# Will this change to a Trainium2 kernel pass its check?

The kernel runs 3 model parts in a row (swinl, fnetl, tinyllama) on the 8 cores of one Trainium2 chip. It is written with Tile and Bass and kept as a source tree under src/, which a build step joins into one file. The check builds it, runs it in the instruction-level simulator with the race detector on, and compares the outputs with a reference. The source before the change passes.

## The change

~~~diff
--- a/src/common/stream.py
+++ b/src/common/stream.py
@@ -1,5 +1,5 @@
 RING = 3
-HEAD = 8
+HEAD = 11
 PIECE = 4096
 class Stream:
     def __init__(self, k):
--- a/src/schedule.py
+++ b/src/schedule.py
@@ -36,7 +36,7 @@
         k.stream.add(loads)
     nc.scalar.preload_act_table(ACT.Exp)
     swinl_loads.small(k)
-    k.stream.until("w_v")
+    k.stream.until("w_v2")
     k.rank = nc.sync.partition_id()
     swinl_loads.small_late(k)
     consts.first(k)
@@ -54,7 +54,7 @@
     tiny_loads.small(k)
     k.stream.until("cos_d0")
     consts.windows(k)
-    k.exchange.send("x_got", t["x_got"][:], t["xw"][:], k.at["x0"], k.at["x1"], k.at["w_v"], rearrange="R (S b) h f -> S (R b) h f")
+    k.exchange.send("x_got", t["x_got"][:], t["xw"][:], k.at["x0"], k.at["x1"], k.at["w_v2"], rearrange="R (S b) h f -> S (R b) h f")
     fnetl_loads.tables(k)
     k.at["y0_zero"] = k.pool.mark(nc.gpsimd.memset(t["y0"][:], 0.0))
     down.pad(k)
@@ -65,14 +65,14 @@
     k.rank_act = nc.scalar.partition_id()
     k.stream.until("sin_d0", k.at["mix_got2_sent"])
     oproj.begin(k)
+    tables.spread(k, (2, 3, 5, 6))
     mix.transpose(k, 0, 7)
+    ln_in.more_columns(k)
     mix.transpose(k, 1, 4)
     oproj.add(k, 0)
     mix.transpose(k, 2, 5)
     oproj.add(k, 1)
     oproj.add(k, 2)
-    ln_in.more_columns(k)
-    tables.spread(k, (2, 3, 5, 6))
     k.pe.wait(k.at["w_up1"])
     warm(k, 4, 7, hot(k))
     ln_mid.normalize(k)
--- a/src/swinl/attention.py
+++ b/src/swinl/attention.py
@@ -3,12 +3,11 @@
 from src.common.types import ACT, AX, BF16, OP
 from src.swinl import mix, qkv
 from src.swinl.config import SCORES, SUMS, TRANSPOSED, VW
-def scores(k, p):
+def bias(k, p):
     nc, t = k.nc, k.t
-    b0 = SCORES[p % 3]
+    b0, m = SCORES[p % 2], p // 2
     k.take(b0, b0 + 1)
-    m = (2 * p) // 4
-    k.pe.wait(k.at["flip"], *k.at[f"qk{m}"], k.at["vtab"])
+    k.pe.wait(k.at["flip"], k.at[f"vtab{m}"])
     out = k.arena.bank(b0, 2).rearrange("p (j s c) -> p j s c", j=2, s=2)
     for j in range(2):
         i = 32 * ((2 * p + j) % 4)
@@ -16,30 +15,39 @@
         for c in range(4):
             over = bass.AP(v.tensor, v.offset + 32 * (3 - c), [v.ap[0], [128, 2], [1, 256]])
             nc.tensor.matmul(out[32 * c : 32 * c + 32, j], lhsT=t["flip"][i : i + 32, :], rhs=over, start=True, stop=False, skip_group_check=True)
+def dots(k, p):
+    nc, t = k.nc, k.t
+    m = p // 2
+    k.pe.wait(k.at[f"q{m}"], k.at[f"k{m}"])
+    out = k.arena.bank(SCORES[p % 2], 2).rearrange("p (j s c) -> p j s c", j=2, s=2)
     for j in range(2):
         i = 32 * ((2 * p + j) % 4)
         for slot in range(2):
             q = t["qT"][i : i + 32, m, 128 * (1 - slot) : 128 * (2 - slot)]
             inst = nc.tensor.matmul(out[:, j, slot], lhsT=q, rhs=t["kT"][i : i + 32, m, :], start=False, stop=True, skip_group_check=True)
     k.at[f"s{p}"] = k.pe.mark(inst)
+def scores(k, p):
+    bias(k, p)
+    dots(k, p)
 def row_max(k, p):
     nc, t = k.nc, k.t
-    s = k.arena.bank(SCORES[p % 3], 2).rearrange("p (j c) -> p j c", c=256)
+    s = k.arena.bank(SCORES[p % 2], 2).rearrange("p (j c) -> p j c", c=256)
     k.dve.wait(k.at[f"s{p}"])
     k.at[f"mx{p}"] = k.dve.mark(nc.vector.tensor_reduce(out=t["mx"][:, p, :], in_=s, axis=AX.X, op=OP.max, negate=True))
-def exp(k, p):
+def exp(k, p, part=(0, 1, 2, 3)):
     nc, t = k.nc, k.t
-    b0 = SCORES[p % 3]
+    b0 = SCORES[p % 2]
     s = k.arena.bank(b0, 2).rearrange("p (j c) -> p j c", c=256)
     k.act.wait(k.at[f"mx{p}"], *([k.at[f"tr{p - 2}_1"]] if p > 1 else []))
-    for j in range(4):
+    for j in part:
         inst = nc.scalar.activation(t["p"][:, p % 2, j, :], s[:, j, :], ACT.Exp, bias=t["mx"][:, p, j : j + 1])
         if j % 2:
             k.at[f"p{p}_{j // 2}"] = k.act.mark(inst)
-    k.give([k.at[f"p{p}_1"]], b0, b0 + 1)
+    if 3 in part:
+        k.give([k.at[f"p{p}_1"]], b0, b0 + 1)
 def transpose(k, p, j):
-    nc, t, bank = k.nc, k.t, TRANSPOSED[p]
-    if j == 0:
+    nc, t, bank = k.nc, k.t, TRANSPOSED[p][j]
+    if j == 0 or bank != TRANSPOSED[p][0]:
         k.take(bank)
     out = k.arena.bank(bank, dtype=BF16).rearrange("p (j c) -> p j c", c=128)
     k.pe.wait(k.at[f"p{p}_{j}"])
@@ -47,78 +55,93 @@
         for slot in range(2):
             inst = nc.tensor.transpose(out[:, 4 * j + 2 * kt + slot, :], t["p"][:, p % 2, 2 * j + slot, 128 * kt : 128 * kt + 128], t["ident"][:])
     k.at[f"tr{p}_{j}"] = k.pe.mark(inst)
-def copy_out(k, p, lane):
-    bank = TRANSPOSED[p]
-    lane.wait(k.at[f"tr{p}_1"], *([k.at[f"av{p - 2}"]] if p > 1 else []))
-    k.at[f"pT{p}"] = copy(k, lane, k.t["pT"][:, p % 2], k.arena.bank(bank, dtype=BF16).rearrange("p (j c) -> p j c", c=128))
-    k.give([k.at[f"pT{p}"]], bank)
+def copy_out(k, p, *lanes):
+    done, n = [], 8 // len(lanes)
+    for j, lane in enumerate(lanes):
+        bank, part = TRANSPOSED[p][j], slice(n * j, n * j + n)
+        lane.wait(k.at[f"tr{p}_{j if len(lanes) > 1 else 1}"], *([k.at[f"av{p - 4}"]] if p > 3 else []))
+        done.append(copy(k, lane, k.t["pT"][:, p % 4, part], k.arena.bank(bank, dtype=BF16).rearrange("p (j c) -> p j c", c=128)[:, part]))
+        k.give(done[-1:], bank)
+    k.at[f"pT{p}"] = done
 def values(k, p):
     nc, t = k.nc, k.t
     m = p // 2
     if p % 2 == 0:
         k.take(SUMS[m])
-    k.pe.wait(k.at["v0"], k.at["v1"], k.at["v_ones"], k.at[f"pT{p}"])
+    k.pe.wait(k.at[f"v{m}"], k.at["v_ones"])
     out = k.arena.bank(SUMS[m])[:, : 8 * VW].rearrange("p (s h c) -> p s h c", s=2, c=VW)
     for j in range(2):
         h = 2 * p + j
+        k.pe.wait(k.at[f"pT{p}"][j if len(k.at[f"pT{p}"]) > 1 else 0])
         for slot in range(2):
             for kt in range(2):
-                inst = nc.tensor.matmul(out[:, slot, h % 4, :], lhsT=t["pT"][:, p % 2, 4 * j + 2 * kt + slot, :], rhs=t["v"][:, kt, h, :], start=kt == 0, stop=kt == 1)
+                inst = nc.tensor.matmul(out[:, slot, h % 4, :], lhsT=t["pT"][:, p % 4, 4 * j + 2 * kt + slot, :], rhs=t["v"][:, kt, h, :], start=kt == 0, stop=kt == 1)
     k.at[f"av{p}"] = k.pe.mark(inst)
 def run(k):
-    qkv.qk(k, 0, 4, 5)
-    qkv.qk_out(k, 0, 4, 5)
-    qkv.qk(k, 1, 6, 7)
-    qkv.qk_out(k, 1, 6, 7)
-    scores(k, 0)
-    scores(k, 1)
-    scores(k, 2)
-    qkv.v_matmuls(k, 0, 4)
-    qkv.v_matmuls(k, 1, 5)
+    dve, act = k.dve, k.act
+    qkv.q(k, 0, 4)
+    qkv.q_out(k, 0, 4, dve)
+    qkv.keys(k, 0, 5)
+    qkv.keys_out(k, 0, 5)
+    bias(k, 0)
+    bias(k, 1)
+    dots(k, 0)
+    dots(k, 1)
     row_max(k, 0)
     row_max(k, 1)
     exp(k, 0)
-    qkv.v_out(k, 0, 4)
-    qkv.v_out(k, 1, 5)
+    qkv.v(k, 0, 6)
+    qkv.q(k, 1, 4)
+    qkv.keys(k, 1, 7)
+    qkv.q_out(k, 1, 4, dve)
+    qkv.v_out(k, 0, 6, dve)
+    qkv.keys_out(k, 1, 7)
+    scores(k, 2)
+    row_max(k, 2)
     exp(k, 1)
-    row_max(k, 2)
     transpose(k, 0, 0)
     transpose(k, 0, 1)
+    copy_out(k, 0, dve)
+    qkv.q(k, 2, 7)
+    exp(k, 2)
+    qkv.q_out(k, 2, 7, act)
     scores(k, 3)
-    qkv.qk(k, 2, 5, 5)
-    exp(k, 2)
-    copy_out(k, 0, k.dve)
-    qkv.qk_out(k, 2, 5, 5)
     row_max(k, 3)
     transpose(k, 1, 0)
     transpose(k, 1, 1)
+    copy_out(k, 1, dve)
+    qkv.keys(k, 2, 6)
+    qkv.keys_out(k, 2, 6)
     scores(k, 4)
-    values(k, 0)
+    row_max(k, 4)
     exp(k, 3)
-    copy_out(k, 1, k.dve)
-    row_max(k, 4)
-    values(k, 1)
+    qkv.v(k, 1, 7)
     transpose(k, 2, 0)
     transpose(k, 2, 1)
+    copy_out(k, 2, dve)
+    qkv.v_out(k, 1, 7, act)
     scores(k, 5)
-    mix.divide(k, 0)
-    copy_out(k, 2, k.act)
+    row_max(k, 5)
     exp(k, 4)
-    row_max(k, 5)
-    values(k, 2)
+    values(k, 0)
+    values(k, 1)
     transpose(k, 3, 0)
     transpose(k, 3, 1)
-    copy_out(k, 3, k.dve)
-    values(k, 3)
+    copy_out(k, 3, dve)
+    mix.divide(k, 0)
+    qkv.v(k, 2, 7)
+    qkv.v_out(k, 2, 7, act)
     exp(k, 5)
     transpose(k, 4, 0)
     transpose(k, 4, 1)
-    copy_out(k, 4, k.dve)
-    mix.divide(k, 1)
+    copy_out(k, 4, dve)
     transpose(k, 5, 0)
     transpose(k, 5, 1)
+    copy_out(k, 5, dve, act)
+    values(k, 2)
+    values(k, 3)
+    mix.divide(k, 1)
     values(k, 4)
-    copy_out(k, 5, k.dve)
     values(k, 5)
     mix.divide(k, 2)
 
--- a/src/swinl/config.py
+++ b/src/swinl/config.py
@@ -6,5 +6,5 @@
 COLS = {"g_a": 0, "b_a": 6, "g_m": 12, "b_m": 18, "b_up": 24}
 ROWS = {"b_q": 48, "b_k": 51}
 COL = {**COLS, **ROWS, "b_qs": 54}
-SCORES, TRANSPOSED, SUMS = (0, 2, 6), (4, 4, 4, 4, 0, 4), (5, 5, 2)
+SCORES, TRANSPOSED, SUMS = (0, 2), ((4, 4), (5, 5), (4, 4), (5, 5), (4, 4), (5, 1)), (6, 6, 0)
 
--- a/src/swinl/ln_in.py
+++ b/src/swinl/ln_in.py
@@ -23,9 +23,10 @@
     x, xn, ready = t["xw"], t["xn"], []
     for i in range(2):
         m = norm.stats(k, t["st1"][:, i, :], [x[:, i, :384], x[:, i, 384:]], k.at[f"x{i}"])
+        if i:
+            shifted = norm.shift(k, t["mv1"][:, 0, :], ready[0])
         ready.append(norm.finish(k, t["st1"][:, i, :], t["mv1"][:, i, :], EPS, m))
-    m = norm.shift(k, t["mv1"][:, 0, :], ready[0])
-    k.act.wait(m, ready[0], k.at["x0"])
+    k.act.wait(shifted, ready[0], k.at["x0"])
     k.at["xn0"] = k.act.mark(nc.scalar.activation(xn[:, 0, :], x[:, 0, :], ACT.Identity, bias=t["mv1"][:, 0, 2:3], scale=t["mv1"][:, 0, 1:2]))
     k.dve.wait(ready[1])
     k.at["xn1"] = k.dve.mark(nc.vector.tensor_scalar(out=xn[:, 1, :], in0=x[:, 1, :], scalar1=t["mv1"][:, 1, 0:1], scalar2=t["mv1"][:, 1, 1:2], op0=OP.subtract, op1=OP.mult))
--- a/src/swinl/loads.py
+++ b/src/swinl/loads.py
@@ -8,8 +8,10 @@
     t, ins = k.t, k.ins
     x = ins["swinl_x"]
     out = [(f"x{i}", t["xw"][:, i, :], x[128 * i : 128 * i + 128, :]) for i in range(2)]
-    out += [(n, t[n][:], runs(ins["swinl_" + n])) for n in ("w_q", "w_k")]
-    out += [("w_v", t["w_v"][:], runs(ins["swinl_w_v"])), ("w_o", t["w_o"][:], tiled(ins["swinl_w_o"]))]
+    for n, m in ("q0", "k0", "v0", "q1", "k1", "q2", "k2", "v1", "v2"):
+        c = slice(128 * int(m), 128 * int(m) + 128)
+        out.append((f"w_{n}{m}", t["w_" + n][:, :, c], runs(ins["swinl_w_" + n])[:, :, c]))
+    out.append(("w_o", t["w_o"][:], tiled(ins["swinl_w_o"])))
     return out + [("w_up1", t["w_up1"][:], runs(ins["swinl_w_up"])), ("w_dn1", t["w_dn1"][:], runs(ins["swinl_w_down"]))]
 def small(k):
     t, ins = k.t, k.ins
@@ -18,8 +20,10 @@
     rows.append((t["b_v"][:], ins["swinl_b_v"][:].unsqueeze(0)))
     k.at["colb_in"] = k.act_side.load([cols["g_a"], cols["b_a"]] + rows)
     pb = ins["swinl_pos_bias"][:, :]
-    table = lambda i: bass.AP(pb.tensor, pb.offset + 2047 * i + 768, [[1, 32], [4 * 2047, 3], [1, 480]])
-    k.at["vtab"] = k.act_side.load([(t["vtab"][32 * i : 32 * i + 32, :, :], table(i)) for i in range(4)])
+    for name, lo, n in (("vtab0", 0, 1), ("vtab1", 1, 2)):
+        table = lambda i: bass.AP(pb.tensor, pb.offset + 2047 * (4 * lo + i) + 768, [[1, 32], [4 * 2047, n], [1, 480]])
+        k.at[name] = k.act_side.load([(t["vtab"][32 * i : 32 * i + 32, lo : lo + n, :], table(i)) for i in range(4)])
+    k.at["vtab2"] = k.at["vtab1"]
     k.late_cols = [cols[n] for n in ("g_m", "b_m", "b_up")]
 def small_late(k):
     t, ins = k.t, k.ins
--- a/src/swinl/plan.py
+++ b/src/swinl/plan.py
@@ -25,7 +25,7 @@
     ("qT", "w_l3", 6144, [128, 3, 256], BF16),
     ("kT", "w_l3", 7680, [128, 3, 256], BF16),
     ("v", "w_l3", 9216, [128, 2, 12, 33], BF16),
-    ("pT", "w_l3", 10816, [128, 2, 8, 128], BF16),
+    ("pT", "w_l3", 25088, [128, 4, 8, 128], BF16),
     ("mix", "w_l3", 14912, [128, 3, 2, 128], BF16),
     ("mix_got", "w_l3", 17984, [128, 3, 2, 128], BF16),
     ("mixT", "w_l3", 19520, [128, 2, 3, 4, 32], BF16),
--- a/src/swinl/qkv.py
+++ b/src/swinl/qkv.py
@@ -10,36 +10,41 @@
         k.pe.wait(k.at[f"hT{kt}"])
         inst = nc.tensor.matmul(out, lhsT=t[w][:, kt, 128 * m : 128 * m + 128], rhs=t["hT"][:, kt, :], start=i == 0, stop=i == 5)
     return k.pe.mark(inst)
-def qk(k, m, bank_q, bank_k):
-    k.take(bank_q, bank_k)
-    k.at[f"q_mm{m}"] = project(k, "w_q", m, k.arena.bank(bank_q)[:, :256], k.at["w_q"])
-    k.at[f"k_mm{m}"] = project(k, "w_k", m, k.arena.bank(bank_k)[:, 256:], k.at["w_k"])
-def qk_out(k, m, bank_q, bank_k):
+def q(k, m, bank):
+    k.take(bank)
+    k.at[f"q_mm{m}"] = project(k, "w_q", m, k.arena.bank(bank)[:, :256], k.at[f"w_q{m}"])
+def q_out(k, m, bank, lane):
     nc, t = k.nc, k.t
-    one = bank_k == bank_q
-    pq, pk = k.arena.bank(bank_q)[:, :256], k.arena.bank(bank_k)[:, 256:]
+    pq = k.arena.bank(bank)[:, :256]
+    lane.wait(k.at[f"q_mm{m}"], k.at["cols_in"])
+    if lane is k.act:
+        inst = nc.scalar.activation(t["qT"][:, m, :], pq, ACT.Identity, bias=col(k, "b_qs", m), scale=SCALE)
+    else:
+        inst = nc.vector.tensor_scalar(out=t["qT"][:, m, :], in0=pq, scalar1=col(k, "b_q", m), scalar2=SCALE, op0=OP.add, op1=OP.mult)
+    k.at[f"q{m}"] = lane.mark(inst)
+    k.give([k.at[f"q{m}"]], bank)
+def keys(k, m, bank):
+    k.take(bank)
+    k.at[f"k_mm{m}"] = project(k, "w_k", m, k.arena.bank(bank)[:, :256], k.at[f"w_k{m}"])
+def keys_out(k, m, bank):
+    nc, t = k.nc, k.t
     k.act.wait(k.at[f"k_mm{m}"], k.at["cols_in"])
-    if one:
-        dq = k.act.mark(nc.scalar.activation(t["qT"][:, m, :], pq, ACT.Identity, bias=col(k, "b_qs", m), scale=SCALE))
-    else:
-        k.dve.wait(k.at[f"q_mm{m}"], k.at["cols_in"])
-        dq = k.dve.mark(nc.vector.tensor_scalar(out=t["qT"][:, m, :], in0=pq, scalar1=col(k, "b_q", m), scalar2=SCALE, op0=OP.add, op1=OP.mult))
-    dk = k.act.mark(nc.scalar.activation(t["kT"][:, m, :], pk, ACT.Identity, bias=col(k, "b_k", m)))
-    k.give([dq], bank_q)
-    k.give([dk], bank_k)
-    k.at[f"qk{m}"] = (dq, dk)
-def v_matmuls(k, i, bank):
+    k.at[f"k{m}"] = k.act.mark(nc.scalar.activation(t["kT"][:, m, :], k.arena.bank(bank)[:, :256], ACT.Identity, bias=col(k, "b_k", m)))
+    k.give([k.at[f"k{m}"]], bank)
+def v(k, m, bank):
     nc, t = k.nc, k.t
     k.take(bank)
-    out = k.arena.bank(bank)[:, :384]
-    k.pe.wait(k.at["w_v"], k.at["colb_in"], k.at["ones"])
-    nc.tensor.matmul(out, lhsT=t["ones"][:], rhs=t["b_v"][:], start=True, stop=False)
+    out = k.arena.bank(bank)[:, :256].rearrange("p (i c) -> p i c", i=2)
+    k.pe.wait(k.at[f"w_v{m}"], k.at["colb_in"], k.at["ones"])
+    c = slice(128 * m, 128 * m + 128)
+    nc.tensor.matmul(out, lhsT=t["ones"][:], rhs=t["b_v"][:, c].unsqueeze(1).to_broadcast([1, 2, 128]), start=True, stop=False, skip_group_check=True)
     for kt in range(6):
-        inst = nc.tensor.matmul(out, lhsT=t["hT"][:, kt, 128 * i : 128 * i + 128], rhs=t["w_v"][:, kt, :], start=False, stop=kt == 5)
-    k.at[f"v_mm{i}"] = k.pe.mark(inst)
-def v_out(k, i, bank):
-    k.dve.wait(k.at[f"v_mm{i}"])
-    src = k.arena.bank(bank)[:, :384].rearrange("p (h c) -> p h c", c=32)
-    k.at[f"v{i}"] = copy(k, k.dve, k.t["v"][:, i, :, :32], src)
-    k.give([k.at[f"v{i}"]], bank)
+        for i in range(2):
+            inst = nc.tensor.matmul(out[:, i, :], lhsT=t["hT"][:, kt, 128 * i : 128 * i + 128], rhs=t["w_v"][:, kt, c], start=False, stop=kt == 5, skip_group_check=True)
+    k.at[f"v_mm{m}"] = k.pe.mark(inst)
+def v_out(k, m, bank, lane):
+    lane.wait(k.at[f"v_mm{m}"])
+    src = k.arena.bank(bank)[:, :256].rearrange("p (i h c) -> p i h c", i=2, c=32)
+    k.at[f"v{m}"] = copy(k, lane, k.t["v"][:, :, 4 * m : 4 * m + 4, :32], src)
+    k.give([k.at[f"v{m}"]], bank)
 
~~~

## Review

The diff moves tile pT in src/swinl/plan.py from w_l3 offset 10816 to 25088 with four slots instead of two. Which tiles are placed in the region w_l3, and at which offsets?

~~~text
$ grep -rnE 'w_l3|"pT"|2[0-9]{4}, \[|3[0-9]{4}, \[' src
src/swinl/plan.py:23:    ("xn", "w_l3", 0, [128, 2, 768], BF16),
src/swinl/plan.py:24:    ("hT", "w_l3", 3072, [128, 6, 256], BF16),
src/swinl/plan.py:25:    ("qT", "w_l3", 6144, [128, 3, 256], BF16),
src/swinl/plan.py:26:    ("kT", "w_l3", 7680, [128, 3, 256], BF16),
src/swinl/plan.py:27:    ("v", "w_l3", 9216, [128, 2, 12, 33], BF16),
src/swinl/plan.py:28:    ("pT", "w_l3", 10816, [128, 2, 8, 128], BF16),
src/swinl/plan.py:29:    ("mix", "w_l3", 14912, [128, 3, 2, 128], BF16),
src/swinl/plan.py:30:    ("mix_got", "w_l3", 17984, [128, 3, 2, 128], BF16),
src/swinl/plan.py:31:    ("mixT", "w_l3", 19520, [128, 2, 3, 4, 32], BF16),
src/swinl/plan.py:32:    ("x_got", "w_l3", 21056, [128, 2, 768], BF16),
src/swinl/plan.py:33:    ("b_v", "w_l3", 24128, [1, 384], BF16),
src/swinl/plan.py:40:    ("h2cg", "w_l3", 45056, [128, 8, 6, 48], BF16),
src/swinl/plan.py:41:    ("hidc", "w_l3", 49664, [128, 3, 3, 128], BF16),
src/swinl/plan.py:42:    ("partc", "w_l3", 51968, [128, 3, 768], BF16),
src/swinl/plan.py:43:    ("redc", "w_l3", 56576, [128, 3, 768], BF16),
src/swinl/plan.py:44:    ("h2eg", "w_l3", 61184, [128, 8, 6, 32], BF16),
src/swinl/plan.py:45:    ("hide", "w_l3", 64256, [128, 3, 2, 128], BF16),
src/swinl/plan.py:46:    ("parte", "w_l3", 65792, [128, 2, 768], BF16),
src/swinl/attention.py:53:    k.at[f"pT{p}"] = copy(k, lane, k.t["pT"][:, p % 2], k.arena.bank(bank, dtype=BF16).rearrange("p (j c) -> p j c", c=128))
src/swinl/attention.py:66:                inst = nc.tensor.matmul(out[:, slot, h % 4, :], lhsT=t["pT"][:, p % 2, 4 * j + 2 * kt + slot, :], rhs=t["v"][:, kt, h, :], start=kt == 0, stop=kt == 1)
src/common/arena.py:9:    "w_l3": 69632,
src/common/consts.py:13:    ("diff", "w_in", 23872, [128, 128], F32),
src/tinyllama/plan.py:3:    ("w_gate", "w_l3", 0, [128, 16, 704], BF16),
src/tinyllama/plan.py:4:    ("w_up3", "w_l3", 22528, [128, 16, 704], BF16),
src/tinyllama/plan.py:5:    ("w_dn3", "w_l3", 45056, [128, 6, 2048], BF16),
src/tinyllama/plan.py:11:    ("gated", "w_dft", 22272, [128, 704], F32),
src/tinyllama/plan.py:12:    ("hid3", "w_dft", 25088, [128, 704], BF16),
src/tinyllama/plan.py:13:    ("hidT3", "w_dft", 26496, [128, 6, 128], BF16),
src/tinyllama/plan.py:14:    ("part3", "w_dft", 28032, [128, 2048], BF16),
src/tinyllama/plan.py:16:    ("y2", "w_in", 21248, [128, 512], BF16),
src/fnetl/plan.py:25:    ("x1g", "w_l3", 45056, [128, 3, 1024], BF16),
~~~

Tile w_up3 in src/tinyllama/plan.py line 4 starts at w_l3 offset 22528, and its 16 x 704 BF16 values take 22528 bytes, so it covers the moved pT at 25088. Hazard one is a load of w_up3 without a wait on pT readers. Where are w_up3 and w_gate loaded and what do they wait for?

~~~text
$ grep -rnE 'w_up3|w_gate|w_dn3|stream\.|pT|"av|av\{|avs|HEAD|RING' src
src/swinl/mix.py:6:    k.dve.wait(k.at[f"av{2 * m + 1}"])
src/swinl/plan.py:28:    ("pT", "w_l3", 10816, [128, 2, 8, 128], BF16),
src/swinl/attention.py:52:    lane.wait(k.at[f"tr{p}_1"], *([k.at[f"av{p - 2}"]] if p > 1 else []))
src/swinl/attention.py:53:    k.at[f"pT{p}"] = copy(k, lane, k.t["pT"][:, p % 2], k.arena.bank(bank, dtype=BF16).rearrange("p (j c) -> p j c", c=128))
src/swinl/attention.py:54:    k.give([k.at[f"pT{p}"]], bank)
src/swinl/attention.py:60:    k.pe.wait(k.at["v0"], k.at["v1"], k.at["v_ones"], k.at[f"pT{p}"])
src/swinl/attention.py:66:                inst = nc.tensor.matmul(out[:, slot, h % 4, :], lhsT=t["pT"][:, p % 2, 4 * j + 2 * kt + slot, :], rhs=t["v"][:, kt, h, :], start=kt == 0, stop=kt == 1)
src/swinl/attention.py:67:    k.at[f"av{p}"] = k.pe.mark(inst)
src/schedule.py:36:        k.stream.add(loads)
src/schedule.py:39:    k.stream.until("w_v")
src/schedule.py:52:    k.stream.until("w_o", k.at["hT5"])
src/schedule.py:55:    k.stream.until("cos_d0")
src/schedule.py:66:    k.stream.until("sin_d0", k.at["mix_got2_sent"])
src/schedule.py:84:    k.stream.until("sin_d1", k.at["h2cg"])
src/schedule.py:94:    k.stream.until("w_gate0", k.at["xg1_sent"])
src/schedule.py:107:    k.stream.until("w_gate2", k.at["x1g2_1_sent"])
src/schedule.py:114:    k.stream.until("w_up33", k.at["red2_2_sent"])
src/schedule.py:122:    k.stream.until("w_dn3_2", k.at["y1c_1_sent"], k.at["xT1_1"], *(k.at[f"redc{i}_sent"] for i in range(3)))
src/schedule.py:130:    k.stream.until("w_dn3_3", *(k.at[f"rede{i}_sent"] for i in range(2)))
src/common/stream.py:1:RING = 3
src/common/stream.py:2:HEAD = 8
src/common/stream.py:7:        self.ring = [k.tc.alloc_semaphore(f"load_{i}") for i in range(RING + HEAD)]
src/common/stream.py:23:            i, turn = (RING + self.n, 0) if self.n < HEAD else ((self.n - HEAD) % RING, (self.n - HEAD) // RING)
src/common/types.py:3:OP, ACT, AX = mybir.AluOpType, mybir.ActivationFunctionType, mybir.AxisListType
src/tinyllama/down.py:10:        inst = nc.tensor.matmul(k.arena.bank(BANKS[n]), lhsT=t["hidT3"][:w, m, :], rhs=t["w_dn3"][:w, m, 512 * n : 512 * n + 512], start=m == 0, stop=m == HID_TILES - 1)
src/tinyllama/down.py:14:    k.pe.wait(k.at["hidT3_0"], k.at["w_dn3_0"], k.at["w_dn3_1"])
src/tinyllama/down.py:19:    k.pe.wait(k.at["hidT3_1"], *(k.at[f"w_dn3_{i}"] for i in range(4)))
src/tinyllama/plan.py:3:    ("w_gate", "w_l3", 0, [128, 16, 704], BF16),
src/tinyllama/plan.py:4:    ("w_up3", "w_l3", 22528, [128, 16, 704], BF16),
src/tinyllama/plan.py:5:    ("w_dn3", "w_l3", 45056, [128, 6, 2048], BF16),
src/tinyllama/loads.py:5:        out.append((f"w_dn3_{i}", t["w_dn3"][:, lo:hi, :], tiled(src[128 * lo : 128 * hi, :])))
src/tinyllama/loads.py:6:    return out + [("w_dn3_3", t["w_dn3"][:64, 5, :], src[640:, :])]
src/tinyllama/loads.py:10:        for name, src in (("w_gate", "tinyllama_w_gate"), ("w_up3", "tinyllama_w_up")):
src/tinyllama/gate_up.py:10:        k.pe.wait(k.at[f"hT3_{kt}"], k.at[f"w_gate{kt // 4}"], k.at[f"w_up3{kt // 4}"])
src/tinyllama/gate_up.py:11:        for b, w in zip(BANKS[c], ("w_gate", "w_up3")):
src/shards.py:20:        "tinyllama_w_gate": (None, ALL),
~~~

The first listing puts the region size of w_l3 in src/common/arena.py line 9, and the diff takes and gives banks through the kernel. Hazards two and three are PSUM bank order and bank overlap. How does src/common/arena.py place tiles and order banks?

~~~text
$ cat -n src/common/arena.py | sed -n '1,60p'
1	from src.common.types import F32
2	ZONES = {
3	    "const": 7680,
4	    "w_in": 24576,
5	    "w_o": 9216,
6	    "w_mlp1": 9216,
7	    "w_dft": 32768,
8	    "w_mlp2": 16384,
9	    "w_l3": 69632,
10	    "out": 25600,
11	    "x2": 17760,
12	}
13	class Arena:
14	    def __init__(self, nc):
15	        self.nc, at, self.base = nc, 0, {}
16	        total = sum(ZONES.values())
17	        self.slab = nc.alloc_sbuf_tensor("arena_slab", [128, total // 4], F32)
18	        start = nc.sbuf_base - total
19	        for zone, size in ZONES.items():
20	            self.base[zone] = start + at
21	            at += size
22	        self.psum = nc.alloc_psum_tensor("arena_psum", [128, 8 * 512], F32)
23	        self.span = {}
24	    def put(self, name, zone, offset, shape, dtype):
25	        size = 4 if dtype == F32 else 2
26	        for n in shape[1:]:
27	            size *= n
28	        assert offset % 32 == 0 and offset + size <= ZONES[zone], (name, offset, size)
29	        t = self.nc.alloc_sbuf_tensor_at(name, list(shape), dtype, offset=self.base[zone] + offset)
30	        self.span[name] = self.base[zone] + offset, self.base[zone] + offset + size
31	        return t
32	    def aliases(self, name):
33	        lo, hi = self.span[name]
34	        return [n for n, (a, b) in self.span.items() if n != name and a < hi and lo < b]
35	    def bank(self, b, n=1, dtype=F32):
36	        ap = self.psum[:, b * 512 : (b + n) * 512]
37	        return ap if dtype == F32 else ap.bitcast(dtype)
~~~

The grep showed src/schedule.py lines 94 and 107 gate loads w_gate0 and w_gate2, and src/common/stream.py line 7 allocates RING plus HEAD semaphores; arena.py line 30 only records spans. HEAD rises from 8 to 11 while swinl_loads grows the list. How does src/common/stream.py assign semaphores, counts and waits to loads?

~~~text
$ cat -n src/common/stream.py | sed -n '1,50p'
1	RING = 3
2	HEAD = 8
3	PIECE = 4096
4	class Stream:
5	    def __init__(self, k):
6	        self.k, self.n, self.queue = k, 0, []
7	        self.ring = [k.tc.alloc_semaphore(f"load_{i}") for i in range(RING + HEAD)]
8	    def add(self, loads):
9	        for name, dst, src in loads:
10	            rows = dst.shape[1] if len(dst.shape) == 3 else 1
11	            step = rows
12	            while step > 1 and 2 * step * dst.shape[-1] > PIECE:
13	                step = -(-step // 2)
14	            for lo in range(0, rows, step):
15	                hi = min(lo + step, rows)
16	                part = (dst, src) if rows == 1 else (dst[:, lo:hi, :], src[:, lo:hi, :])
17	                self.queue.append((name if hi == rows else None, *part))
18	    def until(self, last, *after):
19	        k = self.k
20	        k.sp.wait(*after)
21	        while True:
22	            name, dst, src = self.queue.pop(0)
23	            i, turn = (RING + self.n, 0) if self.n < HEAD else ((self.n - HEAD) % RING, (self.n - HEAD) // RING)
24	            self.n += 1
25	            if turn:
26	                k.sp.wait((self.ring[i], 16 * turn))
27	            k.nc.sync.dma_start(out=dst, in_=src).then_inc(self.ring[i], 16)
28	            self.pieces = getattr(self, "pieces", []) + [(self.ring[i], 16 * (turn + 1))]
29	            if name:
30	                k.at[name], self.pieces = self.pieces, []
31	            if name == last:
32	                return
33	class Side:
34	    def __init__(self, k, lane, name):
35	        self.k, self.lane, self.name, self.n = k, lane, name, 0
36	    def load(self, parts, *after):
37	        sem = self.k.tc.alloc_semaphore(f"{self.name}_{self.n}")
38	        self.n += 1
39	        self.lane.wait(*after)
40	        for dst, src in parts:
41	            self.lane.e.dma_start(out=dst, in_=src).then_inc(sem, 16)
42	        return sem, 16 * len(parts)
~~~

In stream.py line 23 gives the first HEAD pieces one semaphore each, then cycles three. A w_q slice of 6 x 128 x 2 = 1536 bytes is one piece, so 2 + 9 = 11 pieces if swinl loads come first. In which order does src/schedule.py add loads, and what precedes and follows each hunk?

~~~text
$ cat -n src/schedule.py | sed -n '18,97p'
18	from src.tinyllama import plan as tiny_plan
19	def run(tc, ins, outs):
20	    k = Kernel(tc, ins)
21	    for plan in (consts.PLAN, swinl_plan.PLAN, fnetl_plan.PLAN, tiny_plan.PLAN):
22	        k.put(plan)
23	    done = {}
24	    with tc.tile_critical(name="stack", done=done):
25	        start(k)
26	        swinl(k)
27	        fnetl(k)
28	        tinyllama(k)
29	        k.close(done, stores.arrivals(k))
30	    stores.run(k, outs)
31	def hot(k):
32	    return k.t["w_up1"][:].rearrange("p k c -> p (k c)")[:, :512]
33	def start(k):
34	    nc, t = k.nc, k.t
35	    for loads in (swinl_loads.stream(k), fnetl_loads.stream(k), tiny_loads.stream_gate_up(k), tiny_loads.stream_down(k)):
36	        k.stream.add(loads)
37	    nc.scalar.preload_act_table(ACT.Exp)
38	    swinl_loads.small(k)
39	    k.stream.until("w_v")
40	    k.rank = nc.sync.partition_id()
41	    swinl_loads.small_late(k)
42	    consts.first(k)
43	    k.pe.wait(k.at["ident"])
44	    warm(k, 46, 7, t["ident"], 128)
45	    ln_in.normalize(k)
46	    ln_in.columns(k)
47	    warm(k, 8, 7, t["ident"], 128)
48	    consts.reversal(k)
49	    k.at["v_ones"] = k.pool.mark(nc.gpsimd.memset(t["v"][:, :, :, 32:33], 1.0))
50	    nc.gpsimd.remote_dma_hostgen_rebase()
51	    ln_in.transposed(k)
52	    k.stream.until("w_o", k.at["hT5"])
53	    fnetl_loads.small(k)
54	    tiny_loads.small(k)
55	    k.stream.until("cos_d0")
56	    consts.windows(k)
57	    k.exchange.send("x_got", t["x_got"][:], t["xw"][:], k.at["x0"], k.at["x1"], k.at["w_v"], rearrange="R (S b) h f -> S (R b) h f")
58	    fnetl_loads.tables(k)
59	    k.at["y0_zero"] = k.pool.mark(nc.gpsimd.memset(t["y0"][:], 0.0))
60	    down.pad(k)
61	def swinl(k):
62	    nc = k.nc
63	    attention.run(k)
64	    nc.scalar.preload_act_table(ACT.Gelu_apprx_tanh)
65	    k.rank_act = nc.scalar.partition_id()
66	    k.stream.until("sin_d0", k.at["mix_got2_sent"])
67	    oproj.begin(k)
68	    mix.transpose(k, 0, 7)
69	    mix.transpose(k, 1, 4)
70	    oproj.add(k, 0)
71	    mix.transpose(k, 2, 5)
72	    oproj.add(k, 1)
73	    oproj.add(k, 2)
74	    ln_in.more_columns(k)
75	    tables.spread(k, (2, 3, 5, 6))
76	    k.pe.wait(k.at["w_up1"])
77	    warm(k, 4, 7, hot(k))
78	    ln_mid.normalize(k)
79	    ln_mid.transposed(k)
80	    ln_mid.send(k, "c")
81	    consts.pairs(k, fnetl_config.EPS)
82	    fnetl_loads.bias_row(k, k.at["x1_1"])
83	    ln_mid.send(k, "d", k.at["h2cg"])
84	    k.stream.until("sin_d1", k.at["h2cg"])
85	    tables.transpose(k)
86	    warm(k, 15, 1, hot(k))
87	    mlp.up(k, "c", (4, 5, 6))
88	    mlp.down(k, "c", (0, 2, 4), (k.dve, k.act))
89	    for i in range(3):
90	        mlp.send(k, "c", i)
91	    mlp.up(k, "d", (6, 7, 2))
92	    k.dve.wait(k.at["y0_zero"])
93	    mlp.finish(k, "c", 0, ((64, 128),))
94	    k.stream.until("w_gate0", k.at["xg1_sent"])
95	def fnetl(k):
96	    t = k.t
97	    fourier.residual(k)
~~~

Schedule line 35 adds swinl loads first, so 11 single pieces fit HEAD and w_o starts the ring. The moved tables.spread takes 2, 3, 5 and 6 ahead of mix.transpose; a bank order that blocks, a bank still live or a lost mark are further hazards. How do take and give in src/common/kernel.py, the file of the Kernel of line 20, order these?

~~~text
$ cat -n src/common/kernel.py | sed -n '1,75p'
1	from src.common.arena import Arena
2	from src.common.exchange import Exchange
3	from src.common.lanes import Lane
4	from src.common.stream import Side, Stream
5	class Kernel:
6	    def __init__(self, tc, ins):
7	        self.tc, self.nc, self.ins = tc, tc.nc, ins
8	        nc = tc.nc
9	        self.pe, self.act, self.dve = Lane(tc, nc.tensor, "pe"), Lane(tc, nc.scalar, "act"), Lane(tc, nc.vector, "dve")
10	        self.pool, self.sp = Lane(tc, nc.gpsimd, "pool"), Lane(tc, nc.sync, "sp")
11	        self.arena = Arena(nc)
12	        self.t, self.at, self.sent = {}, {}, []
13	        self.bank_free = {b: () for b in range(8)}
14	        self.stream, self.exchange = Stream(self), Exchange(self)
15	        self.act_side, self.pool_side, self.sp_side = Side(self, self.act, "aside"), Side(self, self.pool, "pside"), Side(self, self.sp, "sside")
16	    def put(self, plan):
17	        for name, zone, offset, shape, dtype in plan:
18	            self.t[name] = self.arena.put(name, zone, offset, shape, dtype)
19	    def take(self, *banks):
20	        for b in banks:
21	            self.pe.wait(*self.bank_free[b])
22	    def give(self, marks, *banks):
23	        for b in banks:
24	            self.bank_free[b] = tuple(marks)
25	    def close(self, done, early):
26	        for sem, n in self.sent:
27	            self.pool.wait((sem, n))
28	        self.pool.mark(self.nc.gpsimd.memset(self.t["tiny"][:, 2:3], 0.0))
29	        early = dict(early)
30	        for name in list(early):
31	            for other in self.arena.aliases(name):
32	                early.setdefault(other, early[name])
33	        rest = [self.arena.psum[:]] + [t[:] for n, t in self.t.items() if n not in early]
34	        for lane in (self.pe, self.act, self.dve, self.pool):
35	            done[lane.sem, lane.n] = list(rest)
36	        for name, marks in early.items():
37	            for sem, n in marks:
38	                done.setdefault((sem, n), []).append(self.t[name][:])
~~~

In kernel.py lines 19 to 24 take makes the tensor engine wait on the marks last given for a bank, and give replaces them, so a take emitted before the previous give loses its guard. The diff also removes marks vtab, w_v, w_q, w_k and qk. Which lines of src still name those, the bank tuples or allocate semaphores?

~~~text
$ grep -rnE 'vtab|w_[qkv]"|"v[01]"|qk[{]|SUMS|TRANSPOSED|SCORES|alloc_semaphore|"xw"|"mv1"|"flip"' src
src/swinl/mix.py:3:from src.swinl.config import SUMS, VW
src/swinl/mix.py:7:    pm = k.arena.bank(SUMS[m])[:, : 8 * VW].rearrange("p (s h c) -> p s h c", s=2, c=VW)
src/swinl/mix.py:12:    k.give([k.at[f"mix{m}"]], SUMS[m])
src/swinl/config.py:9:SCORES, TRANSPOSED, SUMS = (0, 2, 6), (4, 4, 4, 4, 0, 4), (5, 5, 2)
src/swinl/plan.py:3:    ("w_q", "w_in", 0, [128, 6, 384], BF16),
src/swinl/plan.py:4:    ("w_k", "w_in", 4608, [128, 6, 384], BF16),
src/swinl/plan.py:5:    ("w_v", "w_in", 9216, [128, 6, 384], BF16),
src/swinl/plan.py:6:    ("vtab", "w_in", 13824, [128, 3, 480], BF16),
src/swinl/plan.py:16:    ("mv1", "const", 4928, [128, 2, 4], F32),
src/swinl/plan.py:21:    ("xw", "w_in", 16704, [128, 2, 768], BF16),
src/swinl/ln_in.py:23:    x, xn, ready = t["xw"], t["xn"], []
src/swinl/ln_in.py:26:        ready.append(norm.finish(k, t["st1"][:, i, :], t["mv1"][:, i, :], EPS, m))
src/swinl/ln_in.py:27:    m = norm.shift(k, t["mv1"][:, 0, :], ready[0])
src/swinl/ln_in.py:29:    k.at["xn0"] = k.act.mark(nc.scalar.activation(xn[:, 0, :], x[:, 0, :], ACT.Identity, bias=t["mv1"][:, 0, 2:3], scale=t["mv1"][:, 0, 1:2]))
src/swinl/ln_in.py:31:    k.at["xn1"] = k.dve.mark(nc.vector.tensor_scalar(out=xn[:, 1, :], in0=x[:, 1, :], scalar1=t["mv1"][:, 1, 0:1], scalar2=t["mv1"][:, 1, 1:2], op0=OP.subtract, op1=OP.mult))
src/swinl/attention.py:5:from src.swinl.config import SCORES, SUMS, TRANSPOSED, VW
src/swinl/attention.py:8:    b0 = SCORES[p % 3]
src/swinl/attention.py:11:    k.pe.wait(k.at["flip"], *k.at[f"qk{m}"], k.at["vtab"])
src/swinl/attention.py:15:        v = t["vtab"][i : i + 32, m, :]
src/swinl/attention.py:18:            nc.tensor.matmul(out[32 * c : 32 * c + 32, j], lhsT=t["flip"][i : i + 32, :], rhs=over, start=True, stop=False, skip_group_check=True)
src/swinl/attention.py:27:    s = k.arena.bank(SCORES[p % 3], 2).rearrange("p (j c) -> p j c", c=256)
src/swinl/attention.py:32:    b0 = SCORES[p % 3]
src/swinl/attention.py:41:    nc, t, bank = k.nc, k.t, TRANSPOSED[p]
src/swinl/attention.py:51:    bank = TRANSPOSED[p]
src/swinl/attention.py:59:        k.take(SUMS[m])
src/swinl/attention.py:60:    k.pe.wait(k.at["v0"], k.at["v1"], k.at["v_ones"], k.at[f"pT{p}"])
src/swinl/attention.py:61:    out = k.arena.bank(SUMS[m])[:, : 8 * VW].rearrange("p (s h c) -> p s h c", s=2, c=VW)
src/swinl/loads.py:10:    out = [(f"x{i}", t["xw"][:, i, :], x[128 * i : 128 * i + 128, :]) for i in range(2)]
src/swinl/loads.py:11:    out += [(n, t[n][:], runs(ins["swinl_" + n])) for n in ("w_q", "w_k")]
src/swinl/loads.py:12:    out += [("w_v", t["w_v"][:], runs(ins["swinl_w_v"])), ("w_o", t["w_o"][:], tiled(ins["swinl_w_o"]))]
src/swinl/loads.py:22:    k.at["vtab"] = k.act_side.load([(t["vtab"][32 * i : 32 * i + 32, :, :], table(i)) for i in range(4)])
src/swinl/qkv.py:15:    k.at[f"q_mm{m}"] = project(k, "w_q", m, k.arena.bank(bank_q)[:, :256], k.at["w_q"])
src/swinl/qkv.py:16:    k.at[f"k_mm{m}"] = project(k, "w_k", m, k.arena.bank(bank_k)[:, 256:], k.at["w_k"])
src/swinl/qkv.py:30:    k.at[f"qk{m}"] = (dq, dk)
src/swinl/qkv.py:35:    k.pe.wait(k.at["w_v"], k.at["colb_in"], k.at["ones"])
src/swinl/qkv.py:38:        inst = nc.tensor.matmul(out, lhsT=t["hT"][:, kt, 128 * i : 128 * i + 128], rhs=t["w_v"][:, kt, :], start=False, stop=kt == 5)
src/schedule.py:39:    k.stream.until("w_v")
src/schedule.py:57:    k.exchange.send("x_got", t["x_got"][:], t["xw"][:], k.at["x0"], k.at["x1"], k.at["w_v"], rearrange="R (S b) h f -> S (R b) h f")
src/common/stream.py:7:        self.ring = [k.tc.alloc_semaphore(f"load_{i}") for i in range(RING + HEAD)]
src/common/stream.py:37:        sem = self.k.tc.alloc_semaphore(f"{self.name}_{self.n}")
(49 lines in all)
~~~

Those lines name the removed marks only in hunks the diff rewrites, though 9 of 49 matches were not printed. Still open is the schedule hunk: tables.spread with banks 2, 3, 5, 6 now precedes mix.transpose on 7, 4 and 5. What do the lines of src/fnetl/tables.py wait for, take, write and give?

~~~text
$ grep -rnE '^.+$' src/fnetl/tables.py
1:from src.common.types import BF16
2:from src.fnetl.config import NORM_ROWS
3:def transpose(k):
4:    nc, t = k.nc, k.t
5:    k.take(7)
6:    k.pe.wait(k.at["t_rows"])
7:    tv = k.arena.bank(7, dtype=BF16)[:, : 3 * 96].rearrange("p (a j c) -> p a j c", j=2, c=48)
8:    for a in range(3):
9:        for j in range(2):
10:            inst = nc.tensor.transpose(tv[:, a, j, :], t["t_rows"][:, j, 128 * a : 128 * a + 128], t["ident"][:48, :48])
11:    k.dve.wait(k.pe.mark(inst), k.at["tT_zero"], k.at["rows2"])
12:    nc.vector.tensor_copy(t["b_up2"][:], t["b_up2b"][:])
13:    nc.vector.tensor_copy(t["tT"][:, :, 0, :48], tv[:, :, 0, :])
14:    k.at["tT"] = k.dve.mark(nc.vector.tensor_scalar_mul(t["tT"][:, :, 1, :48], tv[:, :, 1, :], -1.0))
15:    k.give([k.at["tT"]], 7)
16:def spread(k, banks):
17:    nc, t = k.nc, k.t
18:    k.pe.wait(k.at["rows2"], k.at["consts"])
19:    for i, (name, b) in enumerate(zip(NORM_ROWS, banks)):
20:        k.take(b)
21:        out = k.arena.bank(b)
22:        for h in range(2):
23:            inst = nc.tensor.matmul(out[64 * h : 64 * h + 64, :], lhsT=t["ones"][:, :64], rhs=t["rows2"][:, i, 512 * h : 512 * h + 512], start=True, stop=True)
24:        k.act.wait(k.pe.mark(inst))
25:        k.at[name] = k.act.mark(nc.scalar.copy(t[name][:], out))
26:        k.give([k.at[name]], b)
~~~

In tables.py lines 16 to 26 spread waits for rows2 and consts, overwrites four banks and has the scalar engine copy into the NORM_ROWS tiles with no wait on earlier users of those tiles. Where in src do oproj, mix.transpose and ln_in.more_columns hold banks, and where do the NORM_ROWS tiles lie?

~~~text
$ grep -rnE 'NORM_ROWS|BANKS? = |mix_got2|def (begin|add|more_columns|columns|transpose|shift|finish)|^from src.swinl.config|(fnetl|swinl)/(oproj|ln_in|mix|norm).*take|k\.take\(|"(w_dft|x2|w_mlp2|w_o|out)", [0-9]+, \[(128|1), (512|1024)\]' src
src/swinl/mix.py:3:from src.swinl.config import SUMS, VW
src/swinl/mix.py:14:def transpose(k, m, bank):
src/swinl/mix.py:16:    k.take(bank)
src/swinl/ln_mid.py:3:from src.swinl.config import BATCHES, EPS
src/swinl/ln_mid.py:20:def transposed(k):
src/swinl/ln_mid.py:27:        k.take(b)
src/swinl/mlp.py:4:from src.swinl.config import BATCHES, HIDDEN_TILES
src/swinl/mlp.py:17:                k.take(banks[m])
src/swinl/mlp.py:37:        k.take(b0, b0 + 1)
src/swinl/mlp.py:49:def finish(k, batch, b0, rows, *after):
src/swinl/mlp.py:52:    k.take(b0, b0 + 1)
src/swinl/ln_in.py:3:from src.swinl.config import COL, EPS, SCALE
src/swinl/ln_in.py:4:def columns(k):
src/swinl/ln_in.py:15:def more_columns(k):
src/swinl/ln_in.py:32:def transposed(k):
src/swinl/attention.py:5:from src.swinl.config import SCORES, SUMS, TRANSPOSED, VW
src/swinl/attention.py:9:    k.take(b0, b0 + 1)
src/swinl/attention.py:40:def transpose(k, p, j):
src/swinl/attention.py:43:        k.take(bank)
src/swinl/attention.py:59:        k.take(SUMS[m])
src/swinl/loads.py:2:from src.swinl.config import COLS, ROWS
src/swinl/qkv.py:3:from src.swinl.config import SCALE
src/swinl/qkv.py:14:    k.take(bank_q, bank_k)
src/swinl/qkv.py:33:    k.take(bank)
src/swinl/oproj.py:1:def begin(k):
src/swinl/oproj.py:3:    k.take(0, 1)
src/swinl/oproj.py:10:def add(k, m):
src/schedule.py:66:    k.stream.until("sin_d0", k.at["mix_got2_sent"])
src/common/norm.py:7:def finish(k, st, mv, eps, m):
src/common/norm.py:17:def shift(k, mv, *after):
src/common/warm.py:2:    k.take(bank)
src/common/stream.py:8:    def add(self, loads):
src/tinyllama/down.py:4:BANKS = (6, 7, 0, 1)
src/tinyllama/down.py:13:    k.take(*BANKS)
src/tinyllama/down.py:31:def finish(k):
src/tinyllama/down.py:33:    k.take(SUM)
src/tinyllama/inputs.py:8:def transposed(k):
src/tinyllama/inputs.py:14:        k.take(b)
src/tinyllama/plan.py:17:    ("square", "w_dft", 19456, [128, 1024], BF16),
src/tinyllama/gate_up.py:4:BANKS = ((0, 1), (4, 5))
(69 lines in all)
~~~

oproj.begin takes banks 0 and 1 (src/swinl/oproj.py line 3), apart from spread's 2, 3, 5 and 6, and mix.transpose takes its bank (mix.py line 16). The NORM_ROWS lines were not printed. Where do the tiles that spread now writes earlier lie, and how does src/fnetl load rows2?

~~~text
$ grep -rnE 'NORM_ROWS =|^    \("[a-zA-Z_0-9]+", "[a-z_0-9]+", [0-9]+|at\["rows2"\]|^    \(.*for |PLAN \+?=|rows2' src/fnetl
src/fnetl/config.py:1:NORM_ROWS = ("g_a0", "b_a0", "g_b0", "b_b0")
src/fnetl/tables.py:11:    k.dve.wait(k.pe.mark(inst), k.at["tT_zero"], k.at["rows2"])
src/fnetl/tables.py:18:    k.pe.wait(k.at["rows2"], k.at["consts"])
src/fnetl/tables.py:23:            inst = nc.tensor.matmul(out[64 * h : 64 * h + 64, :], lhsT=t["ones"][:, :64], rhs=t["rows2"][:, i, 512 * h : 512 * h + 512], start=True, stop=True)
src/fnetl/plan.py:2:PLAN = [
src/fnetl/plan.py:3:    ("cos_d", "w_dft", 0, [128, 8, 1024], BF16),
src/fnetl/plan.py:4:    ("sin_d", "w_dft", 16384, [128, 8, 1024], BF16),
src/fnetl/plan.py:5:    ("w_up2", "w_mlp2", 0, [128, 8, 512], BF16),
src/fnetl/plan.py:6:    ("w_dn2", "w_mlp2", 8192, [128, 4, 1024], BF16),
src/fnetl/plan.py:7:    ("rows2", "w_mlp2", 0, [1, 4, 1024], BF16),
src/fnetl/plan.py:8:    ("t_rows", "w_mlp2", 8192, [48, 2, 384], BF16),
src/fnetl/plan.py:9:    ("g_a0", "x2", 12288, [128, 512], BF16),
src/fnetl/plan.py:10:    ("b_a0", "x2", 13312, [128, 512], BF16),
src/fnetl/plan.py:11:    ("g_b0", "x2", 14336, [128, 512], BF16),
src/fnetl/plan.py:12:    ("b_b0", "x2", 15360, [128, 512], BF16),
src/fnetl/plan.py:13:    ("y1r", "x2", 16384, [128, 512], BF16),
src/fnetl/plan.py:14:    ("b_up2b", "const", 5280, [128, 4], BF16),
src/fnetl/plan.py:15:    ("b_up2", "const", 5312, [128, 4], F32),
src/fnetl/plan.py:16:    ("st3", "const", 5344, [128, 6], F32),
src/fnetl/plan.py:17:    ("mv3", "const", 5376, [128, 8], F32),
src/fnetl/plan.py:18:    ("tT", "w_o", 0, [128, 3, 2, 64], BF16),
src/fnetl/plan.py:19:    ("pq", "w_o", 768, [128, 6, 2, 64], BF16),
src/fnetl/plan.py:20:    ("b_dn2", "w_o", 2304, [1, 1024], BF16),
src/fnetl/plan.py:21:    ("x1f", "w_o", 4352, [128, 512], F32),
src/fnetl/plan.py:22:    ("x1b", "w_o", 6400, [128, 512], BF16),
src/fnetl/plan.py:23:    ("y1c", "w_o", 7424, [128, 512], BF16),
src/fnetl/plan.py:24:    ("t1", "w_in", 19200, [128, 512], F32),
src/fnetl/plan.py:25:    ("x1g", "w_l3", 45056, [128, 3, 1024], BF16),
src/fnetl/plan.py:26:    ("xT", "w_dft", 0, [128, 8, 3, 128], BF16),
src/fnetl/plan.py:27:    ("hid2", "w_dft", 6144, [128, 4, 3, 128], BF16),
src/fnetl/plan.py:28:    ("part2", "w_dft", 9216, [128, 3, 1024], BF16),
src/fnetl/plan.py:29:    ("red2", "out", 7680, [128, 3, 1024], BF16),
src/fnetl/plan.py:30:    ("y1g", "out", 13824, [128, 3, 1024], BF16),
src/fnetl/loads.py:21:    parts = [(k.t["rows2"][:, i, :], k.ins["fnetl_" + name][:].unsqueeze(0)) for i, name in enumerate(NORM_ROWS)]
src/fnetl/loads.py:23:    k.at["rows2"] = k.sp_side.load(parts)
~~~

The four tiles lie in zone x2 from 12288 to 15360 plus 512 x 2 bytes, ending at 16384 (src/fnetl/plan.py lines 9 to 12); rows2 is loaded on the sync side in four parts, one per name in NORM_ROWS (src/fnetl/loads.py lines 21 and 23). Who else lies in x2, and which lines carry mix_got sends, the columns of ln_in.more_columns and fixed banks?

~~~text
$ grep -rnE '"x2", |late_cols|colc|cols_late|late_in|exchange\.send|arena\.bank\([0-9]|mix_got|"mix"|at\["(consts|cols|flip|col)[a-z_]*"\]|take\([0-9]' src
src/swinl/mix.py:10:    out = t["mix"][:, m].rearrange("p s (h c) -> p s h c", c=32)
src/swinl/mix.py:13:    k.exchange.send(f"mix_got{m}", t["mix_got"][:, m], t["mix"][:, m], k.at[f"mix{m}"], rearrange="R (S b) i c -> S (R b) i c")
src/swinl/mix.py:17:    k.pe.wait(k.at[f"mix_got{m}"])
src/swinl/mix.py:20:        inst = nc.tensor.transpose(pt[:, i, :], t["mix_got"][:, m, i, :], t["ident"][:])
src/swinl/ln_mid.py:32:        (k.dve, k.act)[half].wait(k.pe.mark(inst), k.at["cols"])
src/swinl/ln_mid.py:47:        k.exchange.send(f"h2{batch}g{i}", out, src[:, lo:hi, :].rearrange("p k c -> p (k c)"), ready, *after, repeat="R p c -> S p R c")
src/swinl/mlp.py:48:    k.exchange.send(f"red{batch}{i}", dst, src, k.at[f"part{batch}{i}"], *after, rearrange="R (S b) f -> S (R b) f")
src/swinl/mlp.py:66:            k.exchange.send(f"xg{n}", t["xg"][:, :, c], t["y0"][80:128, c], done, repeat="R (a b) f -> S (R b) a f", sizes={"a": 3})
src/swinl/plan.py:29:    ("mix", "w_l3", 14912, [128, 3, 2, 128], BF16),
src/swinl/plan.py:30:    ("mix_got", "w_l3", 17984, [128, 3, 2, 128], BF16),
src/swinl/plan.py:34:    ("x1", "x2", 0, [128, 768], F32),
src/swinl/plan.py:35:    ("xn2", "x2", 3072, [128, 768], BF16),
src/swinl/plan.py:36:    ("y0", "x2", 4608, [128, 768], BF16),
src/swinl/plan.py:37:    ("h2c", "x2", 6144, [128, 6, 48], BF16),
src/swinl/plan.py:38:    ("h2d", "x2", 6720, [128, 6, 48], BF16),
src/swinl/plan.py:39:    ("h2e", "x2", 7296, [128, 6, 32], BF16),
src/swinl/plan.py:52:    ("xg", "x2", 7680, [128, 3, 768], BF16),
src/swinl/ln_in.py:7:    k.pe.wait(k.at["colb_in"], k.at["ident"])
src/swinl/ln_in.py:8:    pc = k.arena.bank(2, dtype=BF16)[:, :6]
src/swinl/ln_in.py:10:    k.dve.wait(k.at["colb_in"], m)
src/swinl/ln_in.py:13:    k.at["cols_in"] = k.dve.mark(nc.vector.tensor_scalar_mul(cols[:, 54:57], cols[:, 48:51], SCALE))
src/swinl/ln_in.py:14:    k.give([k.at["cols_in"]], 2)
src/swinl/ln_in.py:16:    k.dve.wait(k.at["colb"])
src/swinl/ln_in.py:17:    k.at["cols"] = k.dve.mark(k.nc.vector.tensor_copy(k.t["cols"][:, 12:27], k.t["colb"][:, 12:27]))
src/swinl/ln_in.py:42:    k.dve.wait(full[0], k.at["cols_in"])
src/swinl/ln_in.py:43:    k.act.wait(full[1], k.at["cols_in"])
src/swinl/attention.py:11:    k.pe.wait(k.at["flip"], *k.at[f"qk{m}"], k.at["vtab"])
src/swinl/loads.py:19:    k.at["colb_in"] = k.act_side.load([cols["g_a"], cols["b_a"]] + rows)
src/swinl/loads.py:23:    k.late_cols = [cols[n] for n in ("g_m", "b_m", "b_up")]
src/swinl/loads.py:27:    k.at["colb"] = k.sp_side.load(k.late_cols + flat)
src/swinl/qkv.py:21:    k.act.wait(k.at[f"k_mm{m}"], k.at["cols_in"])
src/swinl/qkv.py:25:        k.dve.wait(k.at[f"q_mm{m}"], k.at["cols_in"])
src/swinl/qkv.py:35:    k.pe.wait(k.at["w_v"], k.at["colb_in"], k.at["ones"])
src/swinl/oproj.py:3:    k.take(0, 1)
src/swinl/oproj.py:4:    k.pe.wait(k.at["colb"], k.at["consts"], k.at["x_got"])
src/schedule.py:57:    k.exchange.send("x_got", t["x_got"][:], t["xw"][:], k.at["x0"], k.at["x1"], k.at["w_v"], rearrange="R (S b) h f -> S (R b) h f")
src/schedule.py:66:    k.stream.until("sin_d0", k.at["mix_got2_sent"])
src/common/consts.py:29:        k.at["flip"] = pool.then(diagonal(k, t["flip"][:], 1, -32 * i - 31))
src/common/consts.py:40:        k.at["consts"] = pool.then(diagonal(k, t["wsel"][:, 128:144], -1, -16 * r))
src/tinyllama/down.py:27:        k.exchange.send(f"red3_{n}", t["red3"][:, c], t["part3"][32:, c], done, rearrange="R (S b) f -> S (R b) f")
(55 lines in all)
~~~

Zone x2 is clear: xg at 7680 takes 3 x 768 x 2 = 4608 bytes and ends at 12288, where g_a0 begins. mix.py line 13 sends mix_got2 after mark mix2. more_columns waits on colb (ln_in.py line 16). Still open is norm.shift now ahead of norm.finish. Which engines, counts and waits do norm and the lanes in src/common use?

~~~text
$ grep -rnE 'mv\[|mv,|st\[|\bst\b|k\.(dve|pool|act)\.(wait|mark)|self\.n\b|self\.sem|def (mark|wait|then|finish|shift|stats|copy)|seen|wait_ge|then_inc' src/common
src/common/norm.py:2:def stats(k, st, chunks, *after):
src/common/norm.py:3:    k.dve.wait(*after)
src/common/norm.py:5:        m = k.dve.mark(k.nc.vector.bn_stats(out=st[:, 6 * i : 6 * i + 6], in_=x))
src/common/norm.py:7:def finish(k, st, mv, eps, m):
src/common/norm.py:9:    k.dve.wait(m)
src/common/norm.py:10:    k.dve.then(nc.vector.bn_aggr(out=mv[:, 0:2], in_=st))
src/common/norm.py:11:    m = k.dve.mark(nc.vector.tensor_scalar_add(mv[:, 1:2], mv[:, 1:2], eps))
src/common/norm.py:12:    return rsqrt(k, mv[:, 1:2], mv[:, 1:2], m)
src/common/norm.py:14:    k.pool.wait(*after)
src/common/norm.py:16:    return k.pool.mark(k.nc.gpsimd.tensor_tensor(out=out, in0=x, in1=k.t["neg_half"][:n, 0:1], op=OP.pow))
src/common/norm.py:17:def shift(k, mv, *after):
src/common/norm.py:18:    k.dve.wait(*after)
src/common/norm.py:19:    return k.dve.mark(k.nc.vector.scalar_tensor_tensor(out=mv[:, 2:3], in0=mv[:, 0:1], scalar=-1.0, in1=mv[:, 1:2], op0=OP.mult, op1=OP.mult))
src/common/stream.py:6:        self.k, self.n, self.queue = k, 0, []
src/common/stream.py:16:                part = (dst, src) if rows == 1 else (dst[:, lo:hi, :], src[:, lo:hi, :])
src/common/stream.py:23:            i, turn = (RING + self.n, 0) if self.n < HEAD else ((self.n - HEAD) % RING, (self.n - HEAD) // RING)
src/common/stream.py:24:            self.n += 1
src/common/stream.py:27:            k.nc.sync.dma_start(out=dst, in_=src).then_inc(self.ring[i], 16)
src/common/stream.py:35:        self.k, self.lane, self.name, self.n = k, lane, name, 0
src/common/stream.py:37:        sem = self.k.tc.alloc_semaphore(f"{self.name}_{self.n}")
src/common/stream.py:38:        self.n += 1
src/common/stream.py:41:            self.lane.e.dma_start(out=dst, in_=src).then_inc(sem, 16)
src/common/lanes.py:3:        self.e, self.sem, self.n, self.seen = engine, tc.alloc_semaphore(f"{name}_lane"), 0, {}
src/common/lanes.py:4:    def mark(self, inst):
src/common/lanes.py:5:        inst.then_inc(self.sem, 1)
src/common/lanes.py:6:        self.n += 1
src/common/lanes.py:7:        return self.sem, self.n
src/common/lanes.py:8:    def wait(self, *marks):
src/common/lanes.py:14:            if self.seen.get(sem.num, 0) < n:
src/common/lanes.py:15:                self.e.wait_ge(sem, n)
src/common/lanes.py:16:                self.seen[sem.num] = n
src/common/lanes.py:17:    def then(self, inst):
src/common/lanes.py:21:def copy(k, lane, dst, src):
src/common/exchange.py:3:        self.k, self.n = k, 0
src/common/exchange.py:6:        got, sent = tc.alloc_semaphore(f"got_{self.n}", fresh=True), tc.alloc_semaphore(f"sent_{self.n}")
src/common/exchange.py:7:        self.n += 1
src/common/exchange.py:8:        k.pool.wait(*after)
src/common/gather.py:12:    k.pool.wait(*after)
~~~

norm.py shows shift and finish on the vector lane, finish waiting on the stats mark given to it, and the power on the pool lane, so moving shift up keeps its wait on ready[0]. Still open are the semaphore supply for 3 more stream and 1 more side semaphore, and 15 of 55 lines not printed for bank and zone users. Does the changed kernel pass?

## Verdict

1. The change splits q, k, v by head group, gives pT four slots at w_l3 25088, renumbers PSUM banks and moves spread, more_columns and shift.
2. Memory: pT ends at 25088 + 4 x 8 x 128 x 2 = 33280. b_v ends at 24896. w_up3 overlaps, but its load follows schedule.py:66 on the same sync queue; mix_got2_sent follows mix2 (mix.py:13), which needs av5.
3. pT slots: copies 4 and 5 reuse slots 0 and 1 and wait for av0 and av1. Values wait per half of pT5.
4. Banks: take uses the last give (kernel.py:19-24). In the new run each take follows its previous give: bank 6 passes v0, k2, mix0; bank 0 p4_1 before sums; bank 1 p4_1 before the second half of transpose 5. Every wait names a mark issued earlier, so no cycle appears.
5. Stream: 2 + 9 = 11 single pieces equal HEAD, so w_o still begins the ring (stream.py:23).
6. spread: oproj holds banks 0 and 1; g_a0 starts at 12288, where xg ends; mix.transpose takes bank 5 after spread's give.
7. shift waits for ready[0] (norm.py:18); finish keeps its stats mark.
8. The heaviest risk was pT under w_up3; line 66 closes it. Semaphore supply and the unprinted lines remain open, and weigh little.

Forecast: passes.

## The check

~~~text
tile_stack_swinl_fnetl_tinyllama.py: 39 modules, 1421 lines
Relative error of output 0 in the simulator: 4.185e-03
Relative error of output 1 in the simulator: 5.133e-03
Relative error of output 2 in the simulator: 6.572e-03
1 passed
~~~

## What the pass rests on

The check passed on the three outputs with no race reported, so the open points of semaphore supply and unprinted lines did not fail. The verdict weighed the pT reuse, but tr4 already follows av0 on the tensor engine. The new two-lane copy of pT5 has one wait per half. Does losing the scalar half's wait fail, and under which name?

In values of src/swinl/attention.py the tensor engine waits for pT5[j], so the heads of j = 1 wait for the scalar engine's copy of the second half out of bank 1. The edit waits for entry 0 at both j, which is the vector engine's copy. The take of bank 0 for values(4) waits for p4_1, a scalar mark issued before that copy, so it does not cover it. The matmuls of j = 1 in values(5) should then read pT slot 1 unordered with the scalar write, a data race.

~~~diff
--- a/src/swinl/attention.py
+++ b/src/swinl/attention.py
@@ -72,7 +72,7 @@
     out = k.arena.bank(SUMS[m])[:, : 8 * VW].rearrange("p (s h c) -> p s h c", s=2, c=VW)
     for j in range(2):
         h = 2 * p + j
-        k.pe.wait(k.at[f"pT{p}"][j if len(k.at[f"pT{p}"]) > 1 else 0])
+        k.pe.wait(k.at[f"pT{p}"][0])
         for slot in range(2):
             for kt in range(2):
                 inst = nc.tensor.matmul(out[:, slot, h % 4, :], lhsT=t["pT"][:, p % 4, 4 * j + 2 * kt + slot, :], rhs=t["v"][:, kt, h, :], start=kt == 0, stop=kt == 1)
~~~

The build should succeed, and the simulator's race detector likely stops the run with RaceCondition on tile pT, between the scalar engine's copy and a tensor engine matmul in values of src/swinl/attention.py.

~~~text
tile_stack_swinl_fnetl_tinyllama.py: 39 modules, 1421 lines
E   concourse.bass_interp.WorkerRaceCondition: Worker process crashed during simulation: 1 (exit code 1), 2 (exit code 1), 3 (exit code 1), 4 (exit code 1), 5 (exit code 1), 6 (exit code 1), 7 (exit code 1), 8 (exit code 1)
E   Worker 1 raised bass_rust.RaceCondition: Single-core race (core 0)
E   READ(timed_kernel/pT_131) without proper synchronization with prior op WRITE(timed_kernel/pT_131) which is Activation instruction #47, but this READ is only synchronized with Activation instructions through #46.
E   Prior Instruction I-818 : ACT TensorCopy wait:S[pe_lane]>=32 out=[dt.bfloat16@timed_kernel/pT_131_set+1536:[[4096, 128], [1, 512]]] in=[dt.bfloat16@arena_psum_set+1536:[[8192, 128], [1, 512]]]  update:S[act_lane]++1 layer=timed_kernel
E   Current Instruction I-856 :  PE Matmult out=[dt.float32@arena_psum_set+99:[[4096, 128], [1, 33]]] in=[dt.bfloat16@timed_kernel/v_130_set+363:[[792, 128], [1, 33]], dt.bfloat16@timed_kernel/pT_131_set+1536:[[4096, 128], [1, 128]]] start_tensor_calc=True stop_tensor_calc=False tile_size=(128, 128) tile_position=(0, 0)  layer=timed_kernel
E   Prior WRITE AP: PhysicalAccessPattern(ap=[[4096, 128], [1, 512]], offset=1536, dtype=dt.bfloat16, dynamic_ap_info=None, memref='timed_kernel/pT_131', memsetref='timed_kernel/pT_131_set', shape_register=None, bass_ap=None)
E   Current READ AP: PhysicalAccessPattern(ap=[[4096, 128], [1, 128]], offset=1536, dtype=dt.bfloat16, dynamic_ap_info=None, memref='timed_kernel/pT_131', memsetref='timed_kernel/pT_131_set', shape_register=None, bass_ap=None)
E   Shadow view of prior WRITE:526
E   Shadow view of current READ:451
E   Prior Instruction Traceback:
E     File "test_sim_stack_swinl_fnetl_tinyllama.py", line 1161, in test_tile_stack_swinl_fnetl_tinyllama
E       _rtest()
E     File "test_sim_stack_swinl_fnetl_tinyllama.py", line 867, in test_tile_stack_swinl_fnetl_tinyllama
E       _ret = tile_stack_swinl_fnetl_tinyllama_kernel(tc, ins, outs)
E     File "src/main.py:6, in tile_stack_swinl_fnetl_tinyllama_kernel
E       schedule__run(tc, ins, outs)
E     File "src/schedule.py:26, in schedule__run
E       schedule__swinl(k)
E     File "src/schedule.py:63, in schedule__swinl
E       swinl_attention__run(k)
E     File "src/swinl/attention.py:140, in swinl_attention__run
E       swinl_attention__copy_out(k, 5, dve, act)
E     File "src/swinl/attention.py:63, in swinl_attention__copy_out
E       done.append(common_lanes__copy(k, lane, k.t["pT"][:, p % 4, part], k.arena.bank(bank, dtype=common_types__BF16).rearrange("p (j c) -> p j c", c=128)[:, part]))
E     File "src/common/lanes.py:22, in common_lanes__copy
E       return lane.mark(k.nc.scalar.copy(dst, src) if lane is k.act else k.nc.vector.tensor_copy(dst, src))
E   Current Instruction Traceback:
E     File "test_sim_stack_swinl_fnetl_tinyllama.py", line 1161, in test_tile_stack_swinl_fnetl_tinyllama
E       _rtest()
E     File "test_sim_stack_swinl_fnetl_tinyllama.py", line 867, in test_tile_stack_swinl_fnetl_tinyllama
E       _ret = tile_stack_swinl_fnetl_tinyllama_kernel(tc, ins, outs)
E     File "src/main.py:6, in tile_stack_swinl_fnetl_tinyllama_kernel
E       schedule__run(tc, ins, outs)
E     File "src/schedule.py:26, in schedule__run
E       schedule__swinl(k)
E     File "src/schedule.py:63, in schedule__swinl
E       swinl_attention__run(k)
E     File "src/swinl/attention.py:145, in swinl_attention__run
E       swinl_attention__values(k, 5)
E     File "src/swinl/attention.py:78, in swinl_attention__values
E       inst = nc.tensor.matmul(out[:, slot, h % 4, :], lhsT=t["pT"][:, p % 4, 4 * j + 2 * kt + slot, :], rhs=t["v"][:, kt, h, :], start=kt == 0, stop=kt == 1)
E   caused by RuntimeError: in instruction I-856: OpDebugInfo(OpDebugInfoData { op_name: None, tensorizer_id: None, filename: Some("tile_stack_swinl_fnetl_tinyllama.py"), lineno: Some(796), bass_funcname: Some("swinl_attention__values"), kernel_name: Some("test_tile_stack_swinl_fnetl_tinyllama:timed_kernel"), 
E   (The other workers' errors are in this exception's `raised`, and on stderr.)
1 failed
~~~

## Why

In src/swinl/attention.py, copy_out(5) has the vector and scalar engines each write one half of pT slot 1, and in values the tensor engine waits for pT5[j], the mark of the half read. The changed kernel passed. With entry 0 awaited for both halves, the run ended in RaceCondition on pT: the matmul was synchronized with Activation instructions through #46, while the copy was #47. The try altered this wait alone, so it isolates it. The runs do not isolate the move of pT to w_l3 offset 25088, the bank order or HEAD = 11; for these the pass is a joint result.

In these runs the reads of pT in values held where the tensor engine waited for the mark of the copy that wrote the bytes read, and raced where it waited for the other half's copy instead.

Read before the verdict: src/common/arena.py:1-60, src/common/stream.py:1-50, src/schedule.py:18-97, src/common/kernel.py:1-75.
